# Will this change to a Trainium2 kernel pass its check?

The kernel runs 4 model parts in a row (aimv2, gmlpb, mamba370, rnnt) on the 8 cores of one Trainium2 chip. It is written with Tile and Bass and kept as a source tree under src/, which a build step joins into one file. The check builds it, runs it in the instruction-level simulator with the race detector on, and compares the outputs with a reference. The source before the change passes.

## The change

~~~diff
--- a/src/aimv2/attention.py
+++ b/src/aimv2/attention.py
@@ -1,8 +1,7 @@
 from src.aimv2.attend import Attend
 from src.aimv2.config import TILES
-from src.aimv2.loads import own_rows, qkv_weight
+from src.aimv2.loads import own_rows, qkv_weight, x_tile
 from src.aimv2.norm import Norm
-from src.aimv2.plan import XT
 from src.aimv2.qkv import gains, project, scale_weight, values
 from src.aimv2.scores import Scores
 from src.common import consts, vectors
@@ -12,7 +11,7 @@
 from src.common.lanes import Ring
 from src.common.section import behind, finished, section
 from src.gmlpb.position import permute
-EARLY = ("wp0", "wp1", "wo0", "wo1", "gate0")
+WEIGHTS = (3, 5, 9)
 PIECES = (0, 0, 0, 3, 3, 3, 3, 3, 4, 4)
 def attention(k):
     nc = k.nc
@@ -20,15 +19,14 @@
         norm = Norm(k, k.bank[0:2])
         nc.scalar.preload_act_table_set(LN_EXP)
         ready = consts.first(k)
-        norm.load(0)
-        ga, w = k.io[XT], k.io[XT + 1:]
-        ga.dma(nc.sync.dma_start(out=k["garows"][:], in_=k.ins["aimv2_g_a"].rearrange("(k p) -> k p", p=128)))
-        norm.load(1)
-        norm.load(2)
-        norm.load(3)
-        qkv_weight(k, 0, w[0])
-        norm.load(4)
-        qkv_weight(k, 1, w[1])
+        ga, w, own_lane, vector_lane = k.io[TILES], k.io[TILES + 1:TILES + 4], k.io[TILES + 4], k.io[TILES + 5]
+        for i in range(TILES):
+            x_tile(k, i)
+            if i == 0:
+                ga.dma(nc.sync.dma_start(out=k["garows"][:], in_=k.ins["aimv2_g_a"].rearrange("(k p) -> k p", p=128)))
+            if i in WEIGHTS:
+                qkv_weight(k, WEIGHTS.index(i), w[WEIGHTS.index(i)])
+        k.stream.issue("up4")
         k.pool.hold(nc.tensor, ready)
         k.pool.hold(nc.scalar, ready)
         view = gains(k, ga, k.bank[2])
@@ -36,15 +34,12 @@
         feed, scaled = Feed(), {}
         scores = Scores(k, k.bank[6:8], norm.copied)
         def between(i):
-            if i + XT in range(XT + 1, TILES + 1):
-                k.stream.issue(EARLY[i - 1])
             if i == 0:
                 flip_out(k, k["ga"][:].unsqueeze(1), *view)
             if i == 1:
                 scaled[0] = (k.dve, scale_weight(k, 0, w[0], nc.vector, k.dve))
             if i == 3:
                 scaled[1] = (k.dve, scale_weight(k, 1, w[1], nc.vector, k.dve))
-                qkv_weight(k, 2, w[2])
                 scaled[2] = (k.pool, scale_weight(k, 2, w[2], nc.gpsimd, k.pool))
                 feed.add(project(k, 0, 0, norm, k.bank[2], scaled[0]), project(k, 1, 0, norm, k.bank[3], scaled[1]))
             if i == 6:
@@ -56,10 +51,9 @@
                 scores.step()
         norm.run(between)
         consts.rest(k)
-        own = own_rows(k, k.io[XT + 4])
+        own = own_rows(k, own_lane)
         k.pool.hold(nc.gpsimd, k.pool(nc.gpsimd.memset(k["h0"][:], 0.0)))
-        rows = vectors.load(k, k.io[XT + 5])
-        k.stream.issue("up4")
+        rows = vectors.load(k, vector_lane)
         feed.add(project(k, 0, 2, norm, k.bank[2], scaled[0]), project(k, 1, 2, norm, k.bank[3], scaled[1]))
         for n in (0, 0, 1, 0, 0, 1) + (0,) * 8:
             feed.take()
@@ -77,7 +71,7 @@
         k.pe.hold(nc.gpsimd)
         permute(k)
         k.stream.issue("wzv")
-        attend.weights(0, 0)
+        attend.weights(0, 0, lambda j: scores.step(1, 1))
         for b in range(3):
             attend.weights(b, 1, lambda j: scores.step(j % 2, b + 1))
             if b:
@@ -87,12 +81,12 @@
             attend.products(b, 1, lambda r: scores.step(2, b + 1))
             attend.products(b, 2, lambda r: scores.step(1, b + 1))
             if b < 2:
-                attend.weights(b + 1, 0)
+                attend.weights(b + 1, 0, lambda j: scores.step(1, b + 2))
             attend.normalize(b)
         end = attend.place(2)
         finished(k, "send1a", (k.dve, placed))
         finished(k, "send1b", (k.dve, end))
-        finished(k, list(vectors.PLAN), (k.io[XT + 5], rows))
-        finished(k, ["xo_0", "xo_1", "gm_0", "gm_1"], (k.io[XT + 4], own))
+        finished(k, list(vectors.PLAN), (vector_lane, rows))
+        finished(k, ["xo_0", "xo_1", "gm_0", "gm_1"], (own_lane, own))
         behind(k)
 
--- a/src/aimv2/loads.py
+++ b/src/aimv2/loads.py
@@ -1,5 +1,4 @@
 import concourse.bass as bass
-from src.aimv2.plan import XT
 from src.common.dims import A, AB, ABC, B, C, D
 ALL = slice(None)
 def _cols(name, lo, n, k0=0, k1=1024):
@@ -14,7 +13,7 @@
 FIRST += [("gu5", [128, 2, 8, 256], _two(2560, 256))]
 DOWN = [[(f"down{n}{j}", [128, 8, 512], _down(n, j, cnt)) for j, cnt in enumerate((8, 8, 6))] for n in range(2)]
 def x_tile(k, i):
-    k.io[i % XT].dma(k.nc.sync.dma_start(out=k[f"xt{i % XT}"][:], in_=k.ins["aimv2_x"][128 * i:128 * i + 128, :]))
+    k.io[i].dma(k.nc.sync.dma_start(out=k[f"xt{i}"][:], in_=k.ins["aimv2_x"][128 * i:128 * i + 128, :]))
 def qkv_weight(k, i, lane):
     lane.dma(k.nc.sync.dma_start(out=k["wqkv"][:, :, i, :], in_=k.ins[f"aimv2_w_{'qkv'[i]}"].rearrange("(k p) n -> p k n", p=128)))
 def own_rows(k, lane):
--- a/src/aimv2/norm.py
+++ b/src/aimv2/norm.py
@@ -1,6 +1,5 @@
 from src.aimv2.config import TILES
-from src.aimv2.loads import x_tile
-from src.aimv2.plan import XN, XT
+from src.aimv2.plan import XN
 from src.common.dims import ACT, ALU
 from src.common.flips import flip, flip_out
 from src.common.norms import rstd
@@ -8,16 +7,11 @@
 ROOTS = ((0, 1), (1, 3), (3, 5), (5, 7), (7, 9), (9, 10))
 class Norm:
     def __init__(self, k, banks):
-        self.k, self.ready, self.freed, self.turned, self.banks = k, {}, {}, {}, banks
+        self.k, self.freed, self.turned, self.banks = k, {}, {}, banks
         self.drained, self.root, self.copied, self.squared = {}, {}, {}, 0
-    def load(self, i):
-        if i >= XT:
-            self.k.dve.hold(self.k.nc.sync, self.freed[i - XT])
-        x_tile(self.k, i)
-        self.ready[i] = self.k.io[i % XT].n
     def square(self, i):
-        k, nc, xt, st = self.k, self.k.nc, self.k[f"xt{i % XT}"], self.k["stats1"]
-        k.io[i % XT].hold(nc.scalar, self.ready[i])
+        k, nc, xt, st = self.k, self.k.nc, self.k[f"xt{i}"], self.k["stats1"]
+        k.io[i].hold(nc.scalar)
         k.act.hold(nc.scalar, self.squared)
         self.squared = k.act(nc.scalar.activation(k["junk"][:], xt[:], ACT.Square, scale=1 / 32, accum_out=st[:, 0, i:i + 1]))
         for lo, hi in ROOTS:
@@ -27,10 +21,10 @@
     def scale(self, i):
         k, nc = self.k, self.k.nc
         k.act.hold(nc.vector, self.root[i])
-        k.io[i % XT].hold(nc.vector, self.ready[i])
+        k.io[i].hold(nc.vector)
         if i >= XN:
             k.pe.hold(nc.vector, self.turned[i - XN])
-        self.freed[i] = k.dve(nc.vector.tensor_scalar(k[f"xn{i % XN}"][:], k[f"xt{i % XT}"][:], k["stats1"][:, 1, i:i + 1], None, ALU.mult))
+        self.freed[i] = k.dve(nc.vector.tensor_scalar(k[f"xn{i % XN}"][:], k[f"xt{i}"][:], k["stats1"][:, 1, i:i + 1], None, ALU.mult))
     def turn(self, i):
         k = self.k
         k.dve.hold(k.nc.tensor, self.freed[i])
@@ -55,8 +49,6 @@
                 self.square(i + 3)
             if i + 1 < TILES:
                 self.scale(i + 1)
-            if i + XT - 1 in range(XT, TILES):
-                self.load(i + XT - 1)
             self.turn(i)
             self.drain(i)
             between(i)
--- a/src/aimv2/plan.py
+++ b/src/aimv2/plan.py
@@ -1,8 +1,8 @@
-from src.aimv2.config import DIM, T
+from src.aimv2.config import DIM, T, TILES
 from src.common.arena import CONST, EXTRA, RECV
 from src.common.arena import WORK as W
 from src.common.dims import ABC, BF16, D, F32, OWN
-XT, XN, PT = 5, 4, 8
+XN, PT = 4, 8
 PLAN = {
     "hT": (W, [128, 8, T], BF16),
     "wqkv": (W + 20480, [128, 8, 3, 128], BF16),
@@ -13,8 +13,8 @@
     "ga": (W + 34400 + 256, [128, 8], F32),
     "stats1": (W + 34688, [128, 2, 16], F32),
     "junk": (W + 34816, [128, DIM], BF16),
-    **{f"xn{i}": (W + 38912 + 2048 * i, [128, DIM], BF16) for i in range(XN)},
-    **{f"xt{i}": (W + 47104 + 2048 * i, [128, DIM], BF16) for i in range(XT)},
+    **{f"xn{i}": (W + 36864 + 2048 * i, [128, DIM], BF16) for i in range(XN)},
+    **{f"xt{i}": (W + 45056 + 2048 * i, [128, DIM], BF16) for i in range(TILES)},
     **{f"pT{i}": (W + 38912 + 1024 * i, [128, 512], BF16) for i in range(PT)},
     "diag": (W + 47104, [128, 4, 128], BF16),
     "nmb0": (W + 48128, [128, 512], BF16),
--- a/src/common/kit.py
+++ b/src/common/kit.py
@@ -20,7 +20,7 @@
         self.kept, self.used = {}, None
         self.core = tc.nc.sync.partition_id()
         self.pe, self.act, self.dve, self.pool = self.engine_lanes = [Lane(tc, n) for n in ("pe", "act", "dve", "pool")]
-        self.io = [Lane(tc, f"io{i}") for i in range(11)]
+        self.io = [Lane(tc, f"io{i}") for i in range(16)]
         self.lanes = [*self.engine_lanes, *self.io]
         self.loose = set(self.io)
     def place(self, name, offset, shape, dtype=BF16):
--- a/src/gmlpb/dense_out.py
+++ b/src/gmlpb/dense_out.py
@@ -11,6 +11,9 @@
             tiles = slice(8 * h, 8 * h + 8)
             c = dve(nc.vector.tensor_tensor(prod[:, tiles], side[:, tiles], k["uT"][:, tiles], ALU.mult))
             dve.hold(nc.tensor, c)
+            if h == 0:
+                dve.hold(nc.sync, c)
+                k.stream.issue("rin0")
             k.stream.ready(nc.tensor, f"wout{h}")
             for u in range(8 * h, 8 * h + 8):
                 last = nc.tensor.matmul(k.bank[5][0:ABC, :], prod[:, u, :], k[f"wout{h}"][:, u % 8, :], start=u == 0, stop=False)
--- a/src/gmlpb/spatial.py
+++ b/src/gmlpb/spatial.py
@@ -7,13 +7,17 @@
     with section(k, "gmlpb_spatial"):
         recv, wposT, send, one = k["recv2"], k["wposT"], k["send3"], k["ones"]
         row = slice(64, 65)
-        copied = []
+        copied, started = [], False
         for q in range(2):
             for th in range(2):
                 ps = k.bank[2 * q + th]
                 for c in range(8):
                     nc.tensor.matmul(ps[0:ABC, 0:384], recv[:, c, TILE * q:TILE * q + TILE], wposT[:, c, 384 * th:384 * th + 384], start=c == 0, stop=False)
                 n = pe(nc.tensor.matmul(ps[0:ABC, 0:384], one[row, 0:ABC], k["brow"][row, 384 * th:384 * th + 384], start=False, stop=True))
+                if not started:
+                    started = True
+                    pe.hold(nc.sync, n)
+                    k.stream.issue("down12")
                 engine, lane = (nc.vector, k.dve) if th else (nc.scalar, k.act)
                 pe.hold(engine, n)
                 copy = engine.tensor_copy if th else engine.copy
--- a/src/mamba370/sequence.py
+++ b/src/mamba370/sequence.py
@@ -4,7 +4,7 @@
 from src.mamba370 import link
 from src.mamba370.mix import Mix
 from src.mamba370.project import Project, in_order
-from src.mamba370.steps import running_sum, step_sizes
+from src.mamba370.steps import running_sum, softplus, step_sizes
 EXP = "exp_and_others"
 def sequence(k):
     nc = k.nc
@@ -18,14 +18,15 @@
         k.stream.issue("mwo10")
         nc.scalar.preload_act_table_set(EXP)
         p.tile(2, nc.vector, k.dve)
+        ready = softplus(k, ready)
+        p.tile(3, nc.scalar, k.act)
+        p.tile(0, nc.vector, k.dve)
         mix = Mix(k, k.bank[5:7], running_sum(k, ready, k.bank[7], k.bank[0]))
-        p.tile(3, nc.vector, k.dve)
-        p.tile(0, nc.scalar, k.act)
-        mix.spread(0)
         p.conv(2)
         p.tile(1, nc.scalar, k.act)
+        mix.spread(0)
+        p.conv(3)
         mix.fade(0)
-        p.conv(3)
         mix.spread(1)
         p.conv(0)
         got, copied = link.links(k, [(k.dve, p.u[3]), (k.act, mix.rows), *p.evac.values()], [k.bank[1], k.bank[2], k.bank[0]])
--- a/src/mamba370/steps.py
+++ b/src/mamba370/steps.py
@@ -1,9 +1,10 @@
 from src.common.dims import ACT, ALU
 from src.mamba370.config import DT, T
+def wide(t):
+    return t.unsqueeze(1).to_broadcast([128, 4, 4])
 def step_sizes(k, bank):
     nc, pe, act, dve = k.nc, k.pe, k.act, k.dve
-    xb, ab, da, dt = k["xb"], k["ab"], k["da"], k["dtc"]
-    wide = lambda t: t.unsqueeze(1).to_broadcast([128, 4, 4])
+    xb, ab = k["xb"], k["ab"]
     for r in range(4):
         for kt in range(4):
             last = nc.tensor.matmul(bank[:, 4 * r:4 * r + 4], k["mhT"][:, kt, 128 * r:128 * r + 128], k["wf"][:, kt, DT:DT + 4], start=kt == 0, stop=kt == 3)
@@ -13,7 +14,11 @@
     for func, extra in ((ACT.Abs, {}), (ACT.Exp, {"scale": -1.0}), (ACT.Ln, {"bias": 1.0})):
         act.hold(nc.scalar)
         c = act(nc.scalar.activation(ab[:], (xb if func is ACT.Abs else ab)[:], func, **extra))
-    act.hold(nc.vector, c)
+    return c
+def softplus(k, ready):
+    nc, dve = k.nc, k.dve
+    xb, ab, da, dt = k["xb"], k["ab"], k["da"], k["dtc"]
+    k.act.hold(nc.vector, ready)
     dve(nc.vector.scalar_tensor_tensor(dt[:], xb[:], 0.0, ab[:], ALU.max, ALU.add))
     dve.hold(nc.vector)
     return dve(nc.vector.scalar_tensor_tensor(da[:], dt[:], -1.0, wide(k["hf"][:]), ALU.mult, ALU.mult))
~~~

## Review

The change moves ten x tiles to own slots, adds five io lanes, moves stream issues and reorders mamba370 steps. Which byte ranges does src/aimv2/plan.py give to the xt and xn tiles and to their neighbours in the same arena?

~~~text
$ cat -n src/aimv2/plan.py | sed -n '1,60p'
1	from src.aimv2.config import DIM, T
2	from src.common.arena import CONST, EXTRA, RECV
3	from src.common.arena import WORK as W
4	from src.common.dims import ABC, BF16, D, F32, OWN
5	XT, XN, PT = 5, 4, 8
6	PLAN = {
7	    "hT": (W, [128, 8, T], BF16),
8	    "wqkv": (W + 20480, [128, 8, 3, 128], BF16),
9	    "qT": (W + 26624, [128, T], BF16),
10	    "kT": (W + 29184, [128, T], BF16),
11	    "v": (W + 31744, [128, 10, 132], BF16),
12	    "garows": (W + 34400, [8, 128], BF16),
13	    "ga": (W + 34400 + 256, [128, 8], F32),
14	    "stats1": (W + 34688, [128, 2, 16], F32),
15	    "junk": (W + 34816, [128, DIM], BF16),
16	    **{f"xn{i}": (W + 38912 + 2048 * i, [128, DIM], BF16) for i in range(XN)},
17	    **{f"xt{i}": (W + 47104 + 2048 * i, [128, DIM], BF16) for i in range(XT)},
18	    **{f"pT{i}": (W + 38912 + 1024 * i, [128, 512], BF16) for i in range(PT)},
19	    "diag": (W + 47104, [128, 4, 128], BF16),
20	    "nmb0": (W + 48128, [128, 512], BF16),
21	    "nmb1": (W + 49152, [128, 512], BF16),
22	    "mixn": (W + 50176, [128, 4, 128], BF16),
23	    "send1a": (W + 57344, [128, 8, ABC], BF16),
24	    "send1b": (EXTRA + 6144, [128, 8, D], BF16),
25	    "mx": (CONST + 5216, [128, 10, 4], F32),
26	    "nm": (CONST + 5376, [128, 10], F32),
27	    "rinv": (CONST + 5440, [128, 12], F32),
28	    "recv1a": (RECV, [128, 8, ABC], BF16),
29	    "recv1b": (RECV + 1536, [128, 8, D], BF16),
30	    "x1_0": (W, [ABC, DIM], F32),
31	    "x1_1": (W + 4096, [128, 512], F32),
32	    "h2_0": (W + 6144, [ABC, DIM], BF16),
33	    "h2_1": (W + 8192, [128, 512], BF16),
34	    "h2T": (W + 9216, [128, 8, OWN], BF16),
35	    "y0_0": (W + 12352, [ABC, DIM], BF16),
36	    "y0_1": (W + 14400, [128, 512], BF16),
37	    "stats2": (W + 15424, [128, 16], F32),
38	    "hid": (W + 32768, [128, 22, OWN], BF16),
39	    "sg0": (W + 39808, [128, 3, OWN], BF16),
40	    "sg1": (W + 40768, [128, 3, OWN], BF16),
41	    "xo_0": (W + 59136, [ABC, DIM], BF16),
42	    "xo_1": (W + 61184, [128, 512], BF16),
43	    "gm_0": (W + 62208, [ABC, DIM], BF16),
44	    "gm_1": (W + 64256, [128, 512], BF16),
45	}
~~~

With W as base, the new xn tiles would start at 36864, where junk (34816 plus 2048) ends, and the ten xt tiles at 45056, so they would lie under xo_0 at 59136 and gm_0 at 62208. Where does the arena end, and which regions adjoin WORK?

~~~text
$ cat -n src/common/arena.py | sed -n '1,60p'
1	from concourse import mybir
2	from src.common.dims import BF16, F32
3	KB = 1024
4	TOTAL = 206 * KB
5	CONST = 0
6	RECV = 6 * KB
7	WORK = 22 * KB
8	RING = 86 * KB
9	SLOT = 8 * KB
10	SLOTS = 14
11	EXTRA = RING + SLOT * SLOTS
12	class Arena:
13	    def __init__(self, nc):
14	        self.nc = nc
15	        self.slab = nc.alloc_sbuf_tensor("arena", [128, TOTAL], mybir.dt.uint8)
16	        self.base = 16512
17	        self.bank = [nc.alloc_psum_tensor(f"bank{b}", [128, 512], F32) for b in range(8)]
18	    def place(self, name, offset, shape, dtype=BF16):
19	        return self.nc.alloc_sbuf_tensor_at(name, list(shape), dtype, offset=self.base + offset)
~~~

WORK at 22 KB and RING at 86 KB leave 64 KB, 65536 bytes; xt9 ends at 45056 plus ten times 2048, exactly 65536, so the ring is untouched. Each kit lane is a Lane. How does Lane count, wait and clear?

~~~text
$ cat -n src/common/lanes.py | sed -n '1,80p'
1	class Lane:
2	    def __init__(self, tc, name):
3	        self.sem, self.n, self.seen = tc.alloc_semaphore(name), 0, {}
4	    def restart(self):
5	        self.n, self.seen = 0, {}
6	    def __call__(self, inst, by=1):
7	        inst.then_inc(self.sem, by)
8	        self.n += by
9	        return self.n
10	    def dma(self, inst):
11	        return self(inst, 16)
12	    def hold(self, engine, count=None):
13	        count = self.n if count is None else count
14	        if count > self.seen.get(engine.engine, 0):
15	            engine.wait_ge(self.sem, count)
16	            self.seen[engine.engine] = count
17	class Ring:
18	    def __init__(self, items):
19	        self.items, self.turn = list(items), -1
20	        self.credit = [None] * len(self.items)
21	    def restart(self):
22	        self.credit = [None] * len(self.items)
23	    def take(self, *engines):
24	        self.turn += 1
25	        credit = self.credit[self.turn % len(self.items)]
26	        for lane, count in credit or ():
27	            for engine in engines:
28	                lane.hold(engine, count)
29	        return self.items[self.turn % len(self.items)]
30	    def give(self, *credit, back=0):
31	        self.credit[(self.turn - back) % len(self.items)] = credit
~~~

A Lane counts 16 per DMA, waits for its latest count unless one is given, and skips a wait already seen by that engine; restart zeroes the count. How do x_tile, qkv_weight and own_rows queue their DMAs?

~~~text
$ cat -n src/aimv2/loads.py | sed -n '1,40p'
1	import concourse.bass as bass
2	from src.aimv2.plan import XT
3	from src.common.dims import A, AB, ABC, B, C, D
4	ALL = slice(None)
5	def _cols(name, lo, n, k0=0, k1=1024):
6	    return lambda k: [(ALL, k.ins[name][k0:k1, lo:lo + n].rearrange("(k p) n -> p k n", p=128))]
7	def _two(lo, n):
8	    return lambda k: [((ALL, i), k.ins[f"aimv2_w_{m}"][:, lo:lo + n].rearrange("(k p) n -> p k n", p=128)) for i, m in enumerate(("gate", "up"))]
9	def _down(n, j, cnt):
10	    return lambda k: [((ALL, slice(0, cnt)), k.ins["aimv2_w_down"][1024 * j:1024 * j + 128 * cnt, 512 * n:512 * n + 512].rearrange("(k p) n -> p k n", p=128))]
11	FIRST = [(f"wo{j}", [128, 4, 1024], _cols("aimv2_w_o", 0, 1024, 512 * j, 512 * j + 512)) for j in range(2)]
12	for _j in range(5):
13	    FIRST += [(f"{m}{_j}", [128, 8, 512], _cols(f"aimv2_w_{m}", 512 * _j, 512)) for m in ("gate", "up")]
14	FIRST += [("gu5", [128, 2, 8, 256], _two(2560, 256))]
15	DOWN = [[(f"down{n}{j}", [128, 8, 512], _down(n, j, cnt)) for j, cnt in enumerate((8, 8, 6))] for n in range(2)]
16	def x_tile(k, i):
17	    k.io[i % XT].dma(k.nc.sync.dma_start(out=k[f"xt{i % XT}"][:], in_=k.ins["aimv2_x"][128 * i:128 * i + 128, :]))
18	def qkv_weight(k, i, lane):
19	    lane.dma(k.nc.sync.dma_start(out=k["wqkv"][:, :, i, :], in_=k.ins[f"aimv2_w_{'qkv'[i]}"].rearrange("(k p) n -> p k n", p=128)))
20	def own_rows(k, lane):
21	    nc, x, g = k.nc, k.ins["aimv2_x"], k.ins["aimv2_g_m"]
22	    pid = nc.gpsimd.partition_id()
23	    abc, d = k["xo_0"], k["xo_1"]
24	    lane.dma(nc.gpsimd.dma_start(out=abc[0:A, :], in_=x[0:480, :].rearrange("(i r) f -> i r f", i=10)[:, bass.ds(pid * 6, 6), :]))
25	    for out, lo, hi, n in ((abc[A:AB, :], 480, 512, B), (abc[AB:ABC, :], 512, 768, C)):
26	        lane.dma(nc.gpsimd.dma_start(out=out, in_=x[lo:hi, :][bass.ds(pid * n, n), :]))
27	    for n in range(2):
28	        lane.dma(nc.gpsimd.dma_start(out=d[D * n:D * n + D, :], in_=x[768:1280, 512 * n:512 * n + 512][bass.ds(pid * D, D), :]))
29	        lane.dma(nc.gpsimd.dma_start(out=k["gm_1"][D * n:D * n + D, :], in_=g[512 * n:512 * n + 512].partition_broadcast(D)))
30	    lane.dma(nc.gpsimd.dma_start(out=k["gm_0"][:], in_=g.partition_broadcast(ABC)))
31	    return lane.n
~~~

The hazard is xt lying under the tiles of own_rows. In the attention section, what stands between the norm and own_rows, and which own_rows waits were there?

~~~text
$ cat -n src/aimv2/attention.py | sed -n '14,93p'
14	from src.gmlpb.position import permute
15	EARLY = ("wp0", "wp1", "wo0", "wo1", "gate0")
16	PIECES = (0, 0, 0, 3, 3, 3, 3, 3, 4, 4)
17	def attention(k):
18	    nc = k.nc
19	    with section(k, "aimv2_attention"):
20	        norm = Norm(k, k.bank[0:2])
21	        nc.scalar.preload_act_table_set(LN_EXP)
22	        ready = consts.first(k)
23	        norm.load(0)
24	        ga, w = k.io[XT], k.io[XT + 1:]
25	        ga.dma(nc.sync.dma_start(out=k["garows"][:], in_=k.ins["aimv2_g_a"].rearrange("(k p) -> k p", p=128)))
26	        norm.load(1)
27	        norm.load(2)
28	        norm.load(3)
29	        qkv_weight(k, 0, w[0])
30	        norm.load(4)
31	        qkv_weight(k, 1, w[1])
32	        k.pool.hold(nc.tensor, ready)
33	        k.pool.hold(nc.scalar, ready)
34	        view = gains(k, ga, k.bank[2])
35	        warm(k, k.bank[7], 8)
36	        feed, scaled = Feed(), {}
37	        scores = Scores(k, k.bank[6:8], norm.copied)
38	        def between(i):
39	            if i + XT in range(XT + 1, TILES + 1):
40	                k.stream.issue(EARLY[i - 1])
41	            if i == 0:
42	                flip_out(k, k["ga"][:].unsqueeze(1), *view)
43	            if i == 1:
44	                scaled[0] = (k.dve, scale_weight(k, 0, w[0], nc.vector, k.dve))
45	            if i == 3:
46	                scaled[1] = (k.dve, scale_weight(k, 1, w[1], nc.vector, k.dve))
47	                qkv_weight(k, 2, w[2])
48	                scaled[2] = (k.pool, scale_weight(k, 2, w[2], nc.gpsimd, k.pool))
49	                feed.add(project(k, 0, 0, norm, k.bank[2], scaled[0]), project(k, 1, 0, norm, k.bank[3], scaled[1]))
50	            if i == 6:
51	                feed.add(values(k, 0, norm, k.bank[4], scaled[2]))
52	            if i == 7:
53	                feed.add(project(k, 0, 1, norm, k.bank[2], scaled[0]), project(k, 1, 1, norm, k.bank[3], scaled[1]))
54	            feed.take(PIECES[i])
55	            if i > 6:
56	                scores.step()
57	        norm.run(between)
58	        consts.rest(k)
59	        own = own_rows(k, k.io[XT + 4])
60	        k.pool.hold(nc.gpsimd, k.pool(nc.gpsimd.memset(k["h0"][:], 0.0)))
61	        rows = vectors.load(k, k.io[XT + 5])
62	        k.stream.issue("up4")
63	        feed.add(project(k, 0, 2, norm, k.bank[2], scaled[0]), project(k, 1, 2, norm, k.bank[3], scaled[1]))
64	        for n in (0, 0, 1, 0, 0, 1) + (0,) * 8:
65	            feed.take()
66	            if (1, 1) in norm.copied:
67	                scores.step(n, 0)
68	        feed.drain()
69	        attend = Attend(k, scores, [k.bank[b] for b in (2, 3, 6, 7)], k.bank[4:6])
70	        feed.add(values(k, 1, norm, k.bank[5], scaled[2]), values(k, 2, norm, k.bank[4], scaled[2]))
71	        while feed.take():
72	            scores.step(1, 0)
73	        scores.step(12, 0)
74	        k.act.hold(nc.tensor)
75	        k.dve.hold(nc.tensor)
76	        scores.ring = Ring(k.bank[0:2])
77	        k.pe.hold(nc.gpsimd)
78	        permute(k)
79	        k.stream.issue("wzv")
80	        attend.weights(0, 0)
81	        for b in range(3):
82	            attend.weights(b, 1, lambda j: scores.step(j % 2, b + 1))
83	            if b:
84	                placed = attend.place(b - 1)
85	            attend.products(b, 0, lambda r: scores.step(1, b + 1))
86	            attend.weights(b, 2, lambda j: scores.step(j % 2, b + 1))
87	            attend.products(b, 1, lambda r: scores.step(2, b + 1))
88	            attend.products(b, 2, lambda r: scores.step(1, b + 1))
89	            if b < 2:
90	                attend.weights(b + 1, 0)
91	            attend.normalize(b)
92	        end = attend.place(2)
93	        finished(k, "send1a", (k.dve, placed))
~~~

In norm.py, which engines read xt?

~~~text
$ cat -n src/aimv2/norm.py | sed -n '1,70p'
1	from src.aimv2.config import TILES
2	from src.aimv2.loads import x_tile
3	from src.aimv2.plan import XN, XT
4	from src.common.dims import ACT, ALU
5	from src.common.flips import flip, flip_out
6	from src.common.norms import rstd
7	ON_ACT = (4, 7)
8	ROOTS = ((0, 1), (1, 3), (3, 5), (5, 7), (7, 9), (9, 10))
9	class Norm:
10	    def __init__(self, k, banks):
11	        self.k, self.ready, self.freed, self.turned, self.banks = k, {}, {}, {}, banks
12	        self.drained, self.root, self.copied, self.squared = {}, {}, {}, 0
13	    def load(self, i):
14	        if i >= XT:
15	            self.k.dve.hold(self.k.nc.sync, self.freed[i - XT])
16	        x_tile(self.k, i)
17	        self.ready[i] = self.k.io[i % XT].n
18	    def square(self, i):
19	        k, nc, xt, st = self.k, self.k.nc, self.k[f"xt{i % XT}"], self.k["stats1"]
20	        k.io[i % XT].hold(nc.scalar, self.ready[i])
21	        k.act.hold(nc.scalar, self.squared)
22	        self.squared = k.act(nc.scalar.activation(k["junk"][:], xt[:], ACT.Square, scale=1 / 32, accum_out=st[:, 0, i:i + 1]))
23	        for lo, hi in ROOTS:
24	            if i == hi - 1:
25	                c = rstd(k, st[:, 1, lo:hi], st[:, 0, lo:hi], [(k.act, self.squared)])
26	                self.root.update({t: c for t in range(lo, hi)})
27	    def scale(self, i):
28	        k, nc = self.k, self.k.nc
29	        k.act.hold(nc.vector, self.root[i])
30	        k.io[i % XT].hold(nc.vector, self.ready[i])
31	        if i >= XN:
32	            k.pe.hold(nc.vector, self.turned[i - XN])
33	        self.freed[i] = k.dve(nc.vector.tensor_scalar(k[f"xn{i % XN}"][:], k[f"xt{i % XT}"][:], k["stats1"][:, 1, i:i + 1], None, ALU.mult))
34	    def turn(self, i):
35	        k = self.k
36	        k.dve.hold(k.nc.tensor, self.freed[i])
37	        self.wait(k.nc.tensor, i - 2)
38	        self.view, self.turned[i] = flip(k, self.banks[i % 2], k[f"xn{i % XN}"], 128, 8)
39	    def drain(self, i):
40	        k, out = self.k, self.k["hT"][:, :, 128 * i:128 * i + 128]
41	        if i in ON_ACT:
42	            k.pe.hold(k.nc.scalar, self.turned[i])
43	            self.drained[i] = (k.act, k.act(k.nc.scalar.copy(out, self.view)))
44	        else:
45	            self.drained[i] = (k.dve, flip_out(k, out, self.view, self.turned[i]))
46	    def wait(self, engine, tile):
47	        for lane in (self.k.dve, self.k.act):
48	            lane.hold(engine, max((c for t, (at, c) in self.drained.items() if at is lane and t <= tile), default=0))
49	    def run(self, between):
50	        for i in range(3):
51	            self.square(i)
52	        self.scale(0)
53	        for i in range(TILES):
54	            if i + 3 < TILES:
55	                self.square(i + 3)
56	            if i + 1 < TILES:
57	                self.scale(i + 1)
58	            if i + XT - 1 in range(XT, TILES):
59	                self.load(i + XT - 1)
60	            self.turn(i)
61	            self.drain(i)
62	            between(i)
~~~

Scalar squares and vector scales read xt6 to xt9, which now span 57344 to 65536, while own_rows writes xo and gm at 59136 to 65280 from gpsimd right after consts.rest. Does consts.rest make gpsimd wait for the scalar or vector engine?

~~~text
$ cat -n src/common/consts.py | sed -n '1,60p'
1	from src.common.arena import CONST
2	from src.common.dims import ALU, BF16, F32, SEQ, STEPS
3	PLAN = {
4	    "ident": (CONST, [128, 128], BF16),
5	    "ones": (CONST + 256, [128, 128], BF16),
6	    "causal": (CONST + 512, [128, 128], BF16),
7	    "identf": (CONST + 768, [128, 128], F32),
8	    "sel": (CONST + 1280, [128, STEPS, 32], BF16),
9	    "eps": (CONST + 2944, [128, 1], F32),
10	    "fold": (CONST + 2976, [128, 128], F32),
11	    "fold4": (CONST + 4672, [128, 128], F32),
12	    "scrap": (CONST + 5184, [128, 1], F32),
13	    "causalf": (CONST + 5504, [128, 128], F32),
14	    "onef": (CONST + 6016, [128, 1], F32),
15	}
16	def _fill(k, name, value):
17	    k.nc.gpsimd.memset(k[name][:], value)
18	def _diagonals(k, name, fill, step=128):
19	    t, g = k[name][:], k.nc.gpsimd
20	    c = k.pool(g.memset(t, 0.0))
21	    k.pool.hold(g, c)
22	    for shift in range(step - 128, 128, step):
23	        c = k.pool(g.affine_select(out=t, in_=t, compare_op=ALU.not_equal, fill=fill, base=shift, pattern=[[-1, 128]], channel_multiplier=1))
24	        k.pool.hold(g, c)
25	    return c
26	def _causal(k, name):
27	    t, g = k[name][:], k.nc.gpsimd
28	    k.pool.hold(g, k.pool(g.memset(t, 1.0)))
29	    k.pool(g.affine_select(out=t, in_=t, compare_op=ALU.is_ge, fill=0.0, base=0, pattern=[[1, 128]], channel_multiplier=-1))
30	def first(k):
31	    _fill(k, "eps", 1e-5)
32	    _fill(k, "ones", 1.0)
33	    return _diagonals(k, "ident", 1.0)
34	def rest(k):
35	    _fill(k, "onef", 1.0)
36	    _diagonals(k, "identf", 1.0)
37	    _diagonals(k, "fold", 1.0, 64)
38	    _diagonals(k, "fold4", 0.25, 32)
39	    _causal(k, "causal")
40	    _causal(k, "causalf")
41	    t, g = k["sel"], k.nc.gpsimd
42	    k.pool.hold(g, k.pool(g.memset(t[:], 0.0)))
43	    k.pool(g.affine_select(out=t[:, :, 0:SEQ], in_=t[:, :, 0:SEQ], compare_op=ALU.not_equal, fill=1.0, base=0, pattern=[[-SEQ, STEPS], [-1, SEQ]], channel_multiplier=1))
~~~

Consts.rest waits on the pool lane alone. In qkv.py, which waits does scale_weight place on gpsimd for the third weight, and do gains, project or values put further waits on gpsimd ahead of own_rows?

~~~text
$ cat -n src/aimv2/qkv.py | sed -n '1,60p'
1	from src.aimv2.config import CHUNKS, VTILES
2	from src.common.dims import ALU
3	from src.common.flips import flip
4	def gains(k, lane, bank):
5	    k.nc.gpsimd.memset(k["v"][:, :, 128:129], 1.0)
6	    lane.hold(k.nc.tensor)
7	    return flip(k, bank, k["garows"], 8, 1)
8	def scale_weight(k, i, lane, engine, mine):
9	    lane.hold(engine)
10	    k.dve.hold(engine)
11	    for kt in range(8):
12	        last = engine.tensor_scalar(k["wqkv"][:, kt, i], k["wqkv"][:, kt, i], k["ga"][:, kt:kt + 1], None, ALU.mult)
13	    return mine(last)
14	def project(k, i, chunk, norm, bank, scaled):
15	    nc, (c0, n, tile) = k.nc, CHUNKS[chunk]
16	    for kt in range(8):
17	        if kt == 0:
18	            scaled[0].hold(nc.tensor, scaled[1])
19	            norm.wait(nc.tensor, tile)
20	            k.act.hold(nc.tensor, norm.copied.get((i, chunk - 1), 0))
21	        last = nc.tensor.matmul(bank[:, 0:n], k["wqkv"][:, kt, i, :], k["hT"][:, kt, c0:c0 + n], start=kt == 0, stop=kt == 7)
22	        if kt == 7:
23	            k.pe.hold(nc.scalar, k.pe(last))
24	            norm.copied[i, chunk] = k.act(nc.scalar.copy(k["qk"[i] + "T"][:, c0:c0 + n], bank[:, 0:n]))
25	        if kt % 2:
26	            yield
27	def values(k, g, norm, bank, scaled):
28	    nc, (r0, cnt) = k.nc, VTILES[g]
29	    scaled[0].hold(nc.tensor, scaled[1])
30	    norm.wait(nc.tensor, r0 + cnt - 1)
31	    for r in range(cnt):
32	        for kt in range(8):
33	            cols = slice(128 * (r0 + r), 128 * (r0 + r) + 128)
34	            last = nc.tensor.matmul(bank[:, 128 * r:128 * r + 128], k["hT"][:, kt, cols], k["wqkv"][:, kt, 2, :], start=kt == 0, stop=kt == 7)
35	        if r == cnt - 1:
36	            k.pe.hold(nc.scalar, k.pe(last))
37	            norm.copied["v"] = k.act(nc.scalar.copy(k["v"][:, r0:r0 + cnt, 0:128], bank[:, 0:128 * cnt].rearrange("p (r e) -> p r e", e=128)))
38	        yield
~~~

Scale_weight holds gpsimd on the vector count of step 3, before xt6 to xt9 are scaled. Across src/, where does any line hand gpsimd a hold or an instruction that could order own_rows behind the reads of xt6 to xt9?

~~~text
$ grep -rnE gpsimd src
src/aimv2/attention.py:48:                scaled[2] = (k.pool, scale_weight(k, 2, w[2], nc.gpsimd, k.pool))
src/aimv2/attention.py:60:        k.pool.hold(nc.gpsimd, k.pool(nc.gpsimd.memset(k["h0"][:], 0.0)))
src/aimv2/attention.py:77:        k.pe.hold(nc.gpsimd)
src/aimv2/loads.py:22:    pid = nc.gpsimd.partition_id()
src/aimv2/loads.py:24:    lane.dma(nc.gpsimd.dma_start(out=abc[0:A, :], in_=x[0:480, :].rearrange("(i r) f -> i r f", i=10)[:, bass.ds(pid * 6, 6), :]))
src/aimv2/loads.py:26:        lane.dma(nc.gpsimd.dma_start(out=out, in_=x[lo:hi, :][bass.ds(pid * n, n), :]))
src/aimv2/loads.py:28:        lane.dma(nc.gpsimd.dma_start(out=d[D * n:D * n + D, :], in_=x[768:1280, 512 * n:512 * n + 512][bass.ds(pid * D, D), :]))
src/aimv2/loads.py:29:        lane.dma(nc.gpsimd.dma_start(out=k["gm_1"][D * n:D * n + D, :], in_=g[512 * n:512 * n + 512].partition_broadcast(D)))
src/aimv2/loads.py:30:    lane.dma(nc.gpsimd.dma_start(out=k["gm_0"][:], in_=g.partition_broadcast(ABC)))
src/aimv2/qkv.py:5:    k.nc.gpsimd.memset(k["v"][:, :, 128:129], 1.0)
src/common/section.py:26:        k.pool.hold(k.nc.gpsimd)
src/common/section.py:27:        k.pool(k.nc.gpsimd.memset(t[64:65, 0:1], 0.0))
src/common/consts.py:17:    k.nc.gpsimd.memset(k[name][:], value)
src/common/consts.py:19:    t, g = k[name][:], k.nc.gpsimd
src/common/consts.py:27:    t, g = k[name][:], k.nc.gpsimd
src/common/consts.py:41:    t, g = k["sel"], k.nc.gpsimd
src/common/vectors.py:22:    start, pid = nc.gpsimd.dma_start, nc.gpsimd.partition_id()
src/gmlpb/position.py:3:    g = k.nc.gpsimd
src/mamba370/project.py:6:    k.pool(nc.gpsimd.memset(k["pre"][:, :, 0:4], 0.0))
src/mamba370/project.py:8:    for t, (engine, lane) in enumerate(((nc.vector, k.dve), (nc.scalar, k.act), (nc.vector, k.dve), (nc.gpsimd, k.pool))):
src/mamba370/sequence.py:52:        first = mix.finish(0, nc.gpsimd, k.pool)
src/rnnt/last.py:14:        padded = k.pool(nc.gpsimd.memset(k["trC"][:], 0.0))
~~~

Nothing read orders own_rows after the reads of xt6 to xt9. In attend.py, does weights accept a third argument, and where do the pT and mixn writers wait for their banks and tiles?

~~~text
$ cat -n src/aimv2/attend.py | sed -n '1,65p'
1	from src.aimv2.config import BLOCKS, CLASSES, GROUPS, SCALE
2	from src.aimv2.plan import PT
3	from src.common.dims import A, ACT, ALU, BF16, CORES, STEPS
4	class Attend:
5	    def __init__(self, k, scores, banks, acc):
6	        self.k, self.scores, self.banks, self.acc = k, scores, banks, acc
7	        self.freed, self.read, self.exp, self.slot, self.turn = {}, {}, {}, {}, 0
8	        self.acc_free = self.mix_free = 0
9	    def weights(self, b, g, between=lambda j: None):
10	        k, nc, (r0, cnt), (c0, n) = self.k, self.k.nc, GROUPS[g], BLOCKS[b]
11	        for j in range(cnt):
12	            k.act.hold(nc.tensor, self.freed.get(j, 0))
13	            nc.tensor.matmul(self.banks[j][:, 0:n], k["kT"][:, 128 * (r0 + j):128 * (r0 + j) + 128], k["qT"][:, c0:c0 + n], start=True, stop=False)
14	            between(j)
15	        k.act.hold(nc.tensor, self.scores.row_count[b])
16	        for j in range(cnt):
17	            row = slice(32 * j, 32 * j + 1)
18	            last = nc.tensor.matmul(self.banks[j][:, 0:n], k["ones"][row, :], k[f"nmb{b % 2}"][row, 0:n], start=False, stop=True)
19	        self.scores.used[b] = c = k.pe(last)
20	        for j in range(cnt):
21	            s = self.turn % PT
22	            k.pe.hold(nc.scalar, max(c, self.read.get(s, 0)))
23	            self.freed[j] = self.exp[b, r0 + j] = k.act(nc.scalar.activation(k[f"pT{s}"][:, 0:n], self.banks[j][:, 0:n], ACT.Exp, scale=SCALE))
24	            self.slot[b, r0 + j] = s
25	            self.turn += 1
26	    def products(self, b, g, between):
27	        k, nc, (r0, cnt), nt = self.k, self.k.nc, GROUPS[g], BLOCKS[b][1] // 128
28	        if g == 0:
29	            k.act.hold(nc.tensor, self.acc_free)
30	        for r in range(r0, r0 + cnt):
31	            k.act.hold(nc.tensor, self.exp[b, r])
32	            s = self.slot[b, r]
33	            for t in range(nt):
34	                out = self.acc[t // 2][:, 256 * (t % 2):256 * (t % 2) + 129]
35	                last = nc.tensor.matmul(out, k[f"pT{s}"][:, 128 * t:128 * t + 128], k["v"][:, r, 0:129], start=r == 0 and t % 2 == 0, stop=r == 9 and t % 2 == 1, skip_group_check=True)
36	            self.read[s] = self.last_product = k.pe(last)
37	            between(r)
38	    def normalize(self, b):
39	        k, nc, nt = self.k, self.k.nc, BLOCKS[b][1] // 128
40	        k.pe.hold(nc.vector, self.last_product)
41	        for h in range(nt // 2):
42	            k.dve(nc.vector.reciprocal(k["rinv"][:, 4 * b + 2 * h:4 * b + 2 * h + 2], self.acc[h][:].rearrange("p (t f) -> p t f", t=2)[:, :, 128]))
43	        k.dve.hold(nc.scalar)
44	        k.pe.hold(nc.scalar, self.mix_free)
45	        for t in range(nt):
46	            out = self.acc[t // 2][:, 256 * (t % 2):256 * (t % 2) + 128]
47	            last = nc.scalar.activation(k["mixn"][:, t, :], out, ACT.Copy, scale=k["rinv"][:, 4 * b + t:4 * b + t + 1])
48	        self.acc_free = k.act(last)
49	    def place(self, b):
50	        k, nc, nt = self.k, self.k.nc, BLOCKS[b][1] // 128
51	        k.act.hold(nc.tensor, self.acc_free)
52	        bank = self.scores.ring.take(nc.tensor)
53	        ps = bank[:].bitcast(BF16)
54	        for t in range(nt):
55	            last = nc.tensor.transpose(ps[:, 128 * t:128 * t + 128], k["mixn"][:, t, :], k["ident"][:])
56	        self.mix_free = k.pe(last)
57	        k.pe.hold(nc.vector, self.mix_free)
58	        for blk, lo, cols, name, core, cores, off, w in CLASSES:
59	            if blk == b:
60	                out, cells = k[name][:, core:core + cores, off:off + w], ps[:, lo:lo + cols]
61	                if w == A:
62	                    out, cells = out.rearrange("p c (i j) -> p c i j", i=STEPS), cells.rearrange("p (i c j) -> p c i j", i=STEPS, c=CORES)
63	                else:
64	                    cells = cells.rearrange("p (c l) -> p c l", l=w)
65	                last = nc.vector.tensor_copy(out, cells)
~~~

In scores.py, does step bound itself by block, and which waits guard its mx, nm and bank writes when steps come earlier?

~~~text
$ cat -n src/aimv2/scores.py | sed -n '1,60p'
1	from src.aimv2.config import BLOCKS
2	from src.common.dims import ALU, AX
3	from src.common.lanes import Ring
4	class Scores:
5	    def __init__(self, k, banks, copied):
6	        self.k, self.ring, self.copied, self.row_count, self.used = k, Ring(banks), copied, {}, {}
7	        self.todo = [(b, t, j) for b, (c0, n) in enumerate(BLOCKS) for j in range(3) for t in range(c0 // 128, (c0 + n) // 128)]
8	    def step(self, count=1, block=None):
9	        k, nc = self.k, self.k.nc
10	        for _ in range(count):
11	            if not self.todo or block is not None and self.todo[0][0] > block:
12	                return
13	            b, t, j = self.todo.pop(0)
14	            c0, n = BLOCKS[j]
15	            k.act.hold(nc.tensor, max(self.copied[0, b], self.copied[1, j]))
16	            bank = self.ring.take(nc.tensor)
17	            k.pe.hold(nc.vector, k.pe(nc.tensor.matmul(bank[:, 0:n], k["qT"][:, 128 * t:128 * t + 128], k["kT"][:, c0:c0 + n], start=True, stop=True)))
18	            self.ring.give((k.dve, k.dve(nc.vector.tensor_reduce(k["mx"][:, t, j:j + 1], bank[:, 0:n], AX.X, ALU.max))))
19	            if not self.todo or self.todo[0][0] > b:
20	                self.close(b)
21	    def close(self, b):
22	        k, nc, (c0, n) = self.k, self.k.nc, BLOCKS[b]
23	        t0, cnt = c0 // 128, n // 128
24	        k.dve.hold(nc.vector)
25	        k.dve(nc.vector.tensor_reduce(k["nm"][:, t0:t0 + cnt], k["mx"][:, t0:t0 + cnt, 0:3], AX.X, ALU.max, negate=True))
26	        k.dve.hold(nc.vector)
27	        if b:
28	            k.pe.hold(nc.vector, self.used["diag"])
29	        for t in range(cnt):
30	            last = nc.vector.tensor_scalar(k["diag"][:, t, :], k["ident"][:], k["nm"][:, t0 + t:t0 + t + 1], None, ALU.mult)
31	        k.dve.hold(nc.tensor, k.dve(last))
32	        bank = self.ring.take(nc.tensor)
33	        self.used["diag"] = k.pe(nc.tensor.matmul(bank[:, 0:n], k["ones"][:], k["diag"][:, 0:cnt, :], start=True, stop=True))
34	        k.pe.hold(nc.scalar, self.used["diag"])
35	        if b > 1:
36	            k.pe.hold(nc.scalar, self.used[b - 2])
37	        self.row_count[b] = k.act(nc.scalar.copy(k[f"nmb{b % 2}"][:, 0:n], bank[:, 0:n]))
38	        self.ring.give((k.act, self.row_count[b]))
~~~

The gpsimd list shows no wait ahead of own_rows beyond pool counts and scale_weight. Does the check report the xo and gm writes against xt6 to xt9?

## Verdict

1. The change gives each x tile its own slot at W+45056+2048*i, adds io lanes, and moves loads and mamba steps. xt9 ends at 65536, where RING begins (arena.py 7-8).
2. xt6 to xt9 now span 57344 to 65536. xo_0 (59136), xo_1 (61184), gm_0 (62208) and gm_1 (64256 to 65280) lie inside (plan.py 41-44). Before, xt4 ended at 57344, so own_rows needed no wait.
3. own_rows writes these tiles from gpsimd (loads.py 24-30). Ahead of it, consts.rest holds the pool lane alone (consts.py 18-43). scale_weight holds gpsimd on w[2] and the vector count of step 3 (qkv.py 9-10), which reaches scale(4) (norm.py 56-57). The scalar reads of xt7 to xt9 (norm.py 22) and the vector reads of xt6 to xt9 (line 33) come later, with no wait for gpsimd.
4. Added score steps: the waits in scores.py 15-37 and attend.py 12-22 name counts issued earlier, so no cycle appears.
5. The heaviest risk is step 3: DMA writes unordered with reads of the same bytes.

Forecast: data race.

## The check

~~~text
tile_stack_aimv2_gmlpb_mamba370_rnnt.py: 51 modules, 1899 lines
E   concourse.bass_interp.WorkerRaceCondition: Worker process crashed during simulation: 1 (exit code 1), 2 (exit code 1), 3 (exit code 1), 4 (exit code 1), 5 (exit code 1), 6 (exit code 1), 7 (exit code 1), 8 (exit code 1)
E   Worker 1 raised bass_rust.RaceCondition: Single-core race (core 0)
E   WRITE(timed_kernel/xo_0_573) without proper synchronization with prior op READ(timed_kernel/xt6_127) which is DVE instruction #28, but this WRITE is only synchronized with DVE instructions through #26. The current op is SDMA packets on SWDGE queue 0 (qPoolDynamic) engines 0,1,2,3,4,5,6,7,8,9 (#0 on engine 0).
E   Prior Instruction I-357 : DVE TensorScalarPtr wait:S[io6]>=16 out=[dt.bfloat16@timed_kernel/xn2_237_set:[[1024, 128], [1, 1024]]] in=[dt.bfloat16@timed_kernel/xt6_127_set:[[1024, 128], [1, 1024]], dt.float32@timed_kernel/stats1_188_set+22:[[32, 128], [1, 1]]] op0=AluOpType.mult reverse0=False op1=AluOpType.bypass reverse1=False apply_transpose=False is_tensor_scalar_addr=False is_scalar_tensor_tensor=False is_tensor_tensor_scan=False negate_second_output=False  update:S[dve]++1 layer=timed_kernel
E   Current Instruction I-575 :  PL DMACopy out=[dt.bfloat16@timed_kernel/xo_0_573_set:[[1024, 60], [1, 1], [1, 1024]], R64[Pool_bcreg0_lo:Pool_bcreg0_hi]] in=[dt.bfloat16@aimv2_x_set:R[Pool_tmp_4461][[49152, 10], [1024, 6], [1, 1024]], R64[Pool_bcreg0_lo:Pool_bcreg0_hi]] queue=qPoolDynamic mode=Copy oob_is_err=True cce_op=AluOpType.bypass single_packet=False ant_dge_precooked=False  update:S[io14]+=16 layer=timed_kernel
E   Prior READ AP: PhysicalAccessPattern(ap=[[1024, 128], [1, 1024]], offset=0, dtype=dt.bfloat16, dynamic_ap_info=None, memref='timed_kernel/xt6_127', memsetref='timed_kernel/xt6_127_set', shape_register=None, bass_ap=None)
E   Current WRITE AP: PhysicalAccessPattern(ap=[[1024, 60], [1, 1], [1, 1024]], offset=0, dtype=dt.bfloat16, dynamic_ap_info=None, memref='timed_kernel/xo_0_573', memsetref='timed_kernel/xo_0_573_set', shape_register=None, bass_ap=None)
E   Shadow view of prior READ:27
E   Shadow view of current WRITE:216
E   Prior Instruction Traceback:
E     File "test_sim_stack_aimv2_gmlpb_mamba370_rnnt.py", line 1161, in test_tile_stack_aimv2_gmlpb_mamba370_rnnt
E       _rtest()
E     File "test_sim_stack_aimv2_gmlpb_mamba370_rnnt.py", line 867, in test_tile_stack_aimv2_gmlpb_mamba370_rnnt
E       _ret = tile_stack_aimv2_gmlpb_mamba370_rnnt_kernel(tc, ins, outs)
E     File "src/main.py:26, in tile_stack_aimv2_gmlpb_mamba370_rnnt_kernel
E       schedule__run(k)
E     File "src/schedule.py:27, in schedule__run
E       aimv2_attention__attention(k)
E     File "src/aimv2/attention.py:52, in aimv2_attention__attention
E       norm.run(between)
E     File "src/aimv2/norm.py:51, in run
E       self.scale(i + 1)
E     File "src/aimv2/norm.py:27, in scale
E       self.freed[i] = k.dve(nc.vector.tensor_scalar(k[f"xn{i % aimv2_plan__XN}"][:], k[f"xt{i}"][:], k["stats1"][:, 1, i:i + 1], None, common_dims__ALU.mult))
E   Current Instruction Traceback:
E     File "test_sim_stack_aimv2_gmlpb_mamba370_rnnt.py", line 1161, in test_tile_stack_aimv2_gmlpb_mamba370_rnnt
E       _rtest()
E     File "test_sim_stack_aimv2_gmlpb_mamba370_rnnt.py", line 867, in test_tile_stack_aimv2_gmlpb_mamba370_rnnt
E       _ret = tile_stack_aimv2_gmlpb_mamba370_rnnt_kernel(tc, ins, outs)
E     File "src/main.py:26, in tile_stack_aimv2_gmlpb_mamba370_rnnt_kernel
E       schedule__run(k)
E     File "src/schedule.py:27, in schedule__run
E       aimv2_attention__attention(k)
E     File "src/aimv2/attention.py:54, in aimv2_attention__attention
E       own = aimv2_loads__own_rows(k, own_lane)
E     File "src/aimv2/loads.py:23, in aimv2_loads__own_rows
E       lane.dma(nc.gpsimd.dma_start(out=abc[0:common_dims__A, :], in_=x[0:480, :].rearrange("(i r) f -> i r f", i=10)[:, aimv2_loads__bass.ds(pid * 6, 6), :]))
E   caused by RuntimeError: in instruction I-575: OpDebugInfo(OpDebugInfoData { op_name: None, tensorizer_id: None, filename: Some("tile_stack_aimv2_gmlpb_mamba370_rnnt.py"), lineno: Some(529), bass_funcname: Some("aimv2_loads__own_rows"), kernel_name: Some("test_tile_stack_aimv2_gmlpb_mamba370_rnnt:timed_kernel"), 
E   (The other workers' errors are in this exception's `raised`, and on stderr.)
1 failed
~~~

## Finding the cause

The check reports xo_0's write against the vector read of xt6 in norm.scale: the DMA is ordered through vector instruction 26, the read is 28. Which lane does rstd return its count on, and what does it wait for after the squares?

~~~text
$ grep -rnE 'def rstd|def |hold|return|activation|k\.act' src/common/norms.py
2:def rstd(k, out, var, ready=()):
3:    nc, act = k.nc, k.act
5:        lane.hold(nc.scalar, count)
6:    act(nc.scalar.activation(out, var, ACT.Ln, bias=k["eps"][0:out.shape[0], :]))
7:    act.hold(nc.scalar)
8:    return act(nc.scalar.activation(out, out, ACT.Exp, scale=-0.5))
9:def row_stats(k, st, x, n, parts, ready=()):
12:        lane.hold(nc.vector, count)
15:    dve.hold(nc.vector)
17:    return rstd(k, st[0:n, 2:3], st[0:n, 1:2], [(dve, c)])
~~~

rstd runs on scalar, waits for the squares' count and returns a scalar count, and norm.scale holds vector on it, so vector's scale(9) follows square(9). Where are the vectors tiles, which gpsimd writes after own_rows, placed?

~~~text
$ grep -rnE '"h0"|"hdt"|CONST \+|start\(' src
src/aimv2/plan.py:25:    "mx": (CONST + 5216, [128, 10, 4], F32),
src/aimv2/plan.py:26:    "nm": (CONST + 5376, [128, 10], F32),
src/aimv2/plan.py:27:    "rinv": (CONST + 5440, [128, 12], F32),
src/aimv2/dense.py:16:        k.act(nc.scalar.activation(k["hf"][:], k["hdt"][:, 1, :], ACT.Exp))
src/aimv2/attention.py:26:                ga.dma(nc.sync.dma_start(out=k["garows"][:], in_=k.ins["aimv2_g_a"].rearrange("(k p) -> k p", p=128)))
src/aimv2/attention.py:55:        k.pool.hold(nc.gpsimd, k.pool(nc.gpsimd.memset(k["h0"][:], 0.0)))
src/aimv2/loads.py:16:    k.io[i].dma(k.nc.sync.dma_start(out=k[f"xt{i}"][:], in_=k.ins["aimv2_x"][128 * i:128 * i + 128, :]))
src/aimv2/loads.py:18:    lane.dma(k.nc.sync.dma_start(out=k["wqkv"][:, :, i, :], in_=k.ins[f"aimv2_w_{'qkv'[i]}"].rearrange("(k p) n -> p k n", p=128)))
src/aimv2/loads.py:23:    lane.dma(nc.gpsimd.dma_start(out=abc[0:A, :], in_=x[0:480, :].rearrange("(i r) f -> i r f", i=10)[:, bass.ds(pid * 6, 6), :]))
src/aimv2/loads.py:25:        lane.dma(nc.gpsimd.dma_start(out=out, in_=x[lo:hi, :][bass.ds(pid * n, n), :]))
src/aimv2/loads.py:27:        lane.dma(nc.gpsimd.dma_start(out=d[D * n:D * n + D, :], in_=x[768:1280, 512 * n:512 * n + 512][bass.ds(pid * D, D), :]))
src/aimv2/loads.py:28:        lane.dma(nc.gpsimd.dma_start(out=k["gm_1"][D * n:D * n + D, :], in_=g[512 * n:512 * n + 512].partition_broadcast(D)))
src/aimv2/loads.py:29:    lane.dma(nc.gpsimd.dma_start(out=k["gm_0"][:], in_=g.partition_broadcast(ABC)))
src/common/section.py:5:        lane.restart()
src/common/section.py:6:    k.stream.restart()
src/common/outputs.py:12:        start(out=out[0:480, :].rearrange("(i c j) f -> c i (j f)", c=CORES, j=SEQ), in_=g[:, 0:A, :].rearrange("c (i j) f -> c i (j f)", j=SEQ))
src/common/outputs.py:13:        start(out=out[480:512, :].rearrange("(c r) f -> c r f", c=8), in_=g[:, A:AB, :])
src/common/outputs.py:15:            start(out=out[512:768, :].rearrange("(c r) f -> c r f", c=8), in_=g[:, AB:ABC, :])
src/common/outputs.py:24:            k.nc.sync.dma_start(out=rows, in_=g[:, 0:30, :].rearrange("c (i j) f -> c i (j f)", j=SEQ))
src/common/outputs.py:28:            k.nc.sync.dma_start(out=out[768:1280, 512 * n:512 * n + 512].rearrange("(c r) f -> c r f", c=8), in_=g[:, D * n:D * n + D, :])
src/common/stream.py:13:    def restart(self):
src/common/stream.py:31:                lane.dma(k.nc.sync.dma_start(out=t[where], in_=src))
src/common/lanes.py:4:    def restart(self):
src/common/lanes.py:21:    def restart(self):
src/common/consts.py:5:    "ones": (CONST + 256, [128, 128], BF16),
src/common/consts.py:6:    "causal": (CONST + 512, [128, 128], BF16),
src/common/consts.py:7:    "identf": (CONST + 768, [128, 128], F32),
src/common/consts.py:8:    "sel": (CONST + 1280, [128, STEPS, 32], BF16),
src/common/consts.py:9:    "eps": (CONST + 2944, [128, 1], F32),
src/common/consts.py:10:    "fold": (CONST + 2976, [128, 128], F32),
src/common/consts.py:11:    "fold4": (CONST + 4672, [128, 128], F32),
src/common/consts.py:12:    "scrap": (CONST + 5184, [128, 1], F32),
src/common/consts.py:13:    "causalf": (CONST + 5504, [128, 128], F32),
src/common/consts.py:14:    "onef": (CONST + 6016, [128, 1], F32),
src/common/vectors.py:8:    "rows": (CONST + 3488, [ROWS, 128], BF16),
src/common/vectors.py:9:    "cols": (CONST + 3744, [128, ROWS], F32),
src/common/vectors.py:10:    "urows": (CONST + 4032, [16, 96], BF16),
src/common/vectors.py:11:    "ucols": (CONST + 4224, [96, 16], F32),
src/common/vectors.py:12:    "skip": (CONST + 4288, [128, 2], BF16),
src/common/vectors.py:13:    "hdt": (CONST + 4320, [128, 2, 4], BF16),
(62 lines in all)
~~~

In check.log, do all printed errors name xo_0 and xt6, or do other tiles and other engines appear among the races?

~~~text
$ grep -rnE 'without proper synchronization|WRITE\(|READ\(' check.log
527:E   WRITE(timed_kernel/xo_0_573) without proper synchronization with prior op READ(timed_kernel/xt6_127) which is DVE instruction #28, but this WRITE is only synchronized with DVE instructions through #26. The current op is SDMA packets on SWDGE queue 0 (qPoolDynamic) engines 0,1,2,3,4,5,6,7,8,9 (#0 on engine 0).
~~~

The vector tiles lie in CONST, and h0's place did not appear. The one race printed in check.log names xo_0's write against xt6, read by vector. Does a gpsimd wait for the last scale, just ahead of own_rows, order the write behind the vector and the scalar reads?

The message names the gpsimd DMA into xo_0 from own_rows against the read of xt6 by vector; the one printed message is worker 1's. The change gave x tiles ten slots, so xt6 spans W+57344 to W+59392 and xo_0 starts at W+59136; xt7 to xt9 lie under the rest of xo and gm. Before, xt4 ended at W+57344, so no order was needed. Gpsimd waits for the vector count of step 3 in scale_weight and then for pool counts alone, so the DMA may start before scale(6) to scale(9). The new xt line of src/aimv2/plan.py set it off. Vector's scale(9) waits for root[9], a scalar count after square(9), so waiting for freed[9] orders own_rows after both kinds of read.

~~~diff
--- a/src/aimv2/attention.py
+++ b/src/aimv2/attention.py
@@ -51,6 +51,7 @@
                 scores.step()
         norm.run(between)
         consts.rest(k)
+        k.dve.hold(nc.gpsimd, norm.freed[TILES - 1])
         own = own_rows(k, own_lane)
         k.pool.hold(nc.gpsimd, k.pool(nc.gpsimd.memset(k["h0"][:], 0.0)))
         rows = vectors.load(k, vector_lane)
~~~

The kernel should build and the race on xo_0 against xt6 should be gone, for both scalar and vector reads, since gpsimd then follows scale(9). The check likely passes; the wait names a vector count issued earlier, so it closes no cycle.

~~~text
tile_stack_aimv2_gmlpb_mamba370_rnnt.py: 51 modules, 1900 lines
Relative error of output 0 in the simulator: 3.386e-03
Relative error of output 1 in the simulator: 5.303e-03
Relative error of output 2 in the simulator: 7.127e-03
Relative error of output 3 in the simulator: 8.396e-03
1 passed
~~~

## Why

In src/aimv2/plan.py the change gives each x tile its own slot, so xt6 spans W+57344 to W+59392 and reaches into xo_0 at W+59136. The DMA that own_rows starts on gpsimd had no order behind the scale of xt6: the printed RaceCondition, worker 1's, names xo_0's write against that vector read, #28, with order only through #26. By the code the scalar square of xt6 was unordered too, and by the offsets xt7 to xt9 also lie under xo and gm, but no printed message names these. With a gpsimd hold on norm.freed[TILES - 1] ahead of own_rows, the check passes; no run tries an earlier count.

In these runs own_rows held when its destinations lay clear of the x tiles or when it waited for the last scale, and failed when they overlapped without that wait.

Read before the verdict: src/aimv2/plan.py:1-60, src/common/arena.py:1-60, src/common/lanes.py:1-80, src/aimv2/loads.py:1-40, src/aimv2/attention.py:14-93, src/aimv2/norm.py:1-70, src/common/consts.py:1-60, src/aimv2/qkv.py:1-60, src/aimv2/attend.py:1-65, src/aimv2/scores.py:1-60.
